# Will this change to a Trainium2 kernel pass its check?

The kernel runs 3 model parts in a row (unet, mamba780, pythia1b) on the 8 cores of one Trainium2 chip. It is written with Tile and Bass and kept as a source tree under src/, which a build step joins into one file. The check builds it, runs it in the instruction-level simulator with the race detector on, and compares the outputs with a reference. The source before the change passes.

## The change

~~~diff
--- a/src/common/project.py
+++ b/src/common/project.py
@@ -1,6 +1,6 @@
 from src.common.exchange import arrival
 ALL = range(10)
-def pieces(k, n, value, cut, width, products):
+def pieces(k, n, value, cut, width, products, aside=None):
     def part(product, chunks, a, b, first, last):
         bank, lhs, rhs, done = product
         for ch in chunks:
@@ -8,7 +8,9 @@
         if last and done is not None:
             mm.then_inc(done, 1)
     k.pe.wait_ge(arrival(k, n, "A"), value)
-    for p in products:
+    for i, p in enumerate(products):
+        if aside and aside[0] == i:
+            aside[1](k)
         part(p, range(8), 0, cut, True, False)
     k.pe.wait_ge(arrival(k, n, "F"), 2 * value)
     for p in products:
--- a/src/mamba/conv.py
+++ b/src/mamba/conv.py
@@ -1,8 +1,7 @@
 from src.common.kernel import ACT, ALU
 TAPS = (3, 4, 0, 1, 2)
 LEFT = 8
-PLACE = (1, 2, 0, 3, 4)
-READY = (2, 3, 1, 7, 8)
+READY = (5, 6, 4, 7, 8)
 def pad(k):
     k.dve.memset(k.sb["gT24"][:], 0.0)
     k.dve.memset(k.sb["uS"][:, :, 0:LEFT], 0.0).then_inc(k.sem("mc.dv"), 1)
@@ -13,7 +12,7 @@
     v.tensor_tensor(k.sb["uS"][:, x, LEFT : LEFT + 384], k.ps[1 + x][:, 0:384], k.sb["Rb"][:], ALU.mult).then_inc(k.sem("mc.dv"), 1)
 def taps(k, x):
     pe, s = k.pe, k.sb
-    pe.wait_ge(k.sem("mc.dv"), 2 + PLACE[x])
+    pe.wait_ge(k.sem("mc.dv"), 2 + x)
     for j in range(4):
         at = LEFT - 3 + j
         mm = pe.matmul(k.ps[1 + x][:, 0:384], s["dg"][:, 4 * TAPS[x] + j], s["uS"][:, x, at : at + 384], start=(j == 0), stop=(j == 3))
--- a/src/mamba/decay.py
+++ b/src/mamba/decay.py
@@ -5,8 +5,8 @@
     s, v, a, dv, ac = k.sb, k.dve, k.act, k.sem("md.dv"), k.sem("md.ac")
     a.wait_ge(k.sem("mp.dv"), 5)
     a.activation(s["na"][:], s["b18"][:, 6:12], ACT.Exp).then_inc(ac, 1)
-    v.wait_ge(k.sem("mj.pe"), 6)
-    v.wait_ge(k.sem("mn.pool"), 1)
+    v.wait_ge(k.sem("mj.pe"), 3)
+    v.wait_ge(k.sem("mn.ac"), 2)
     v.tensor_tensor(blocks(s["dx"][:]), blocks(bank[:, 0:18]), s["rst"][:].unsqueeze(2).to_broadcast([128, 3, 6]), ALU.mult).then_inc(dv, 1)
     v.wait_ge(dv, 1)
     v.tensor_tensor(blocks(s["dx"][:]), blocks(s["dx"][:]), s["b18"][:, 0:6].unsqueeze(1).to_broadcast([128, 3, 6]), ALU.add).then_inc(dv, 1)
@@ -39,13 +39,18 @@
     a.activation(s["er"][:], s["nrl"][:], ACT.Exp, scale=-1.0).then_inc(ac, 1)
     a.activation(s["de"][:], s["de"][:], ACT.Exp).then_inc(ac, 1)
     a.activation(s["et"][:], s["tot"][:], ACT.Exp).then_inc(ac, 1)
-def fades(k, g, bank):
+def factors(k):
+    s, v, dv = k.sb, k.dve, k.sem("md.dv")
+    v.wait_ge(k.sem("md.ac"), 7)
+    v.tensor_tensor(s["f2"][:], s["dt"][:, 0:12], s["de"][:, 0:12], ALU.mult).then_inc(dv, 1)
+    v.wait_ge(dv, 10)
+    v.tensor_tensor(s["f3"][:], s["f2"][:, 0:6], s["et"][:, 6:12], ALU.mult).then_inc(dv, 1)
+def fades(k, g, bank, sem, value):
     s, pe, a, fp, fa = k.sb, k.pe, k.act, k.sem("mf.pe"), k.sem("mf.ac")
     n = 4 if g < 4 else 2
     if g == 0:
-        pe.wait_ge(k.sem("md.dv"), 9)
-    elif g >= 2:
-        pe.wait_ge(fa, 4 * (g - 1))
+        pe.wait_ge(k.sem("md.dv"), 6)
+    pe.wait_ge(k.sem(sem), value)
     pe.matmul(bank[:, 0 : 128 * n], s["eye_bf"][:], s["mask4"][:, 0 : 128 * n], start=True, stop=False)
     for i in range(n):
         q = 4 * g + i
--- a/src/mamba/gate.py
+++ b/src/mamba/gate.py
@@ -1,20 +1,17 @@
 from src.common.kernel import ACT, ALU, BF
 from src.common.turn import columns, turn as turn_blocks
 from src.mamba.config import MINE
-def copy_z(k, c, bank):
+from src.mamba.ssd import CARRIED_DV, INSIDE
+def silu(k, c, bank):
     k.act.wait_ge(k.sem("mj.pe"), 11 - c)
-    k.act.wait_ge(k.sem("mn.pool"), 1)
-    k.act.activation(k.sb["sz"][:, c], bank[:, 0:MINE], ACT.Identity, scale=k.sb["rst"][:, c : c + 1]).then_inc(k.sem("mg.z"), 1)
-def silu(k, c):
-    k.act.wait_ge(k.sem("mg.z"), 3 - c)
-    k.act.activation(k.sb["sz"][:, c], k.sb["sz"][:, c], ACT.Silu).then_inc(k.sem("mg.ac"), 1)
+    k.act.activation(k.sb["sz"][:, c], bank[:, 0:MINE], ACT.Silu, scale=k.sb["rst"][:, c : c + 1]).then_inc(k.sem("mg.ac"), 1)
 def gate(k, c, bank):
     s, v, a = k.sb, k.dve, k.act
-    v.wait_ge(k.sem("ms.pe"), 10 - 2 * c)
+    v.wait_ge(k.sem("ms.pe"), INSIDE[c])
     v.wait_ge(k.sem("mg.ac"), 3 - c)
     y = bank[:, 0:MINE]
     if c:
-        v.wait_ge(k.sem("ms.dv"), 14 - c)
+        v.wait_ge(k.sem("ms.dv"), CARRIED_DV[c])
         v.tensor_tensor(s["ysum"][:, c - 1], y, s["ysum"][:, c - 1], ALU.add).then_inc(k.sem("mg.dv"), 1)
         v.wait_ge(k.sem("mg.dv"), 3 - c)
         y = s["ysum"][:, c - 1]
--- a/src/mamba/norm.py
+++ b/src/mamba/norm.py
@@ -1,9 +1,8 @@
 from src.common.exchange import arrival
 from src.common.kernel import ACT, ALU
-from src.common.roots import by_pool
 from src.mamba.config import CH, CHUNKS, EPS
 GATHER = 4
-SPLIT = (("mn.sqd", range(0, 6)), ("mn.sqa", range(6, 10)))
+SPLIT = (("mn.sqd", range(0, 7)), ("mn.sqa", range(7, 10)))
 def squares(k):
     y, sq = k.sb["yT"], k.sb["sq"]
     for eng in (k.dve, k.act):
@@ -23,11 +22,14 @@
     mm.then_inc(tp, 1)
     v.wait_ge(tp, 1)
     v.tensor_scalar(s["rst"][:], bank[:, 0:3], 1.0 / CH, EPS, ALU.mult, ALU.add).then_inc(dv, 1)
-    k.pool.wait_ge(dv, 1)
-    by_pool(k, s["rst"][:]).then_inc(k.sem("mn.pool"), 1)
+    a, ac, rst = k.act, k.sem("mn.ac"), s["rst"][:]
+    a.wait_ge(dv, 1)
+    a.activation(rst, rst, ACT.Ln).then_inc(ac, 1)
+    a.wait_ge(ac, 1)
+    a.activation(rst, rst, ACT.Exp, scale=-0.5).then_inc(ac, 1)
 def spread(k, bank):
     s, pe, tp = k.sb, k.pe, k.sem("mn.pe")
-    pe.wait_ge(k.sem("mn.pool"), 1)
+    pe.wait_ge(k.sem("mn.ac"), 2)
     for i in range(3):
         mm = pe.matmul(bank[:, 128 * i : 128 * i + 128], s["rst"][:, i : i + 1].to_broadcast([128, 128]), s["eye"][:])
     mm.then_inc(tp, 1)
--- a/src/mamba/plan.py
+++ b/src/mamba/plan.py
@@ -26,9 +26,10 @@
     ("gcol", (P, 17), F32), ("tapc", (P, 20), F32), ("b18", (P, 18), F32), ("skc", (P, 3), F32), ("rst", (P, 3), F32),
     ("dx", (P, 18), F32), ("dl", (P, 18), F32), ("dt", (P, 18), F32), ("da", (P, 18), F32), ("na", (P, 6), F32), ("nrl", (P, 18), F32),
     ("tot", (P, 18), F32), ("er", (P, 18), F32), ("de", (P, 18), F32), ("et", (P, 18), F32), ("ssq", (P, 3), F32),
-    ("rs", (96, 3), F32), ("rs24", (24, 1), F32), ("pickx", (P, 80), F32)])
+    ("rs", (96, 3), F32), ("rs24", (24, 1), F32), ("pickx", (P, 80), F32),
+    ("f2", (P, 12), F32), ("f3", (P, 6), F32)])
 PLAN += pack("UG", 12288, [("pb2", (P, CH), BF)])
-PLAN += pack("MA", 16992, [("rxs", (96, 3, 512), BF)])
+PLAN += pack("MA", 16992, [("rxs", (96, 3, 512), BF), ("vald3", (P, MINE), BF)])
 FIRST = UNET_LOADS
 L_U, L_UX, L_BC, L_BCX, L_Z, L_ZX, L_KP = range(FIRST, FIRST + 7)
 LOADS = FIRST + 7
--- a/src/mamba/proj.py
+++ b/src/mamba/proj.py
@@ -1,14 +1,16 @@
+from src.common.exchange import arrival
 from src.common.project import pieces, whole
 from src.mamba.config import BC, MINE, U
 from src.mamba.norm import GATHER
-def first(k, banks):
+def first(k, banks, aside):
     y, w = k.sb["yT"], k.sb["wub"]
     k.pe.wait_ge(k.sem("mp.w"), 14)
     pieces(k, GATHER, 48, 256, 384, [
-        (bank, lambda ch, at=at: w[:, ch, at : at + 128], lambda ch, a, b: y[:, ch, a:b], k.sem("mj.pe")) for bank, at in zip(banks, (U, BC, BC + 128))])
+        (bank, lambda ch, at=at: w[:, ch, at : at + 128], lambda ch, a, b: y[:, ch, a:b], k.sem("mj.pe")) for bank, at in zip(banks, (U, BC, BC + 128))], (2, aside))
 def dt(k, bank):
     y, w = k.sb["yT"], k.sb["wdt"]
-    k.pe.wait_ge(k.sem("un.y"), 4)
+    for piece, value in (("F", 96), ("B", 48)):
+        k.pe.wait_ge(arrival(k, GATHER, piece), value)
     k.pe.wait_ge(k.sem("mp.w"), 23)
     for i in range(3):
         whole(k, bank[:, 6 * i : 6 * i + 6], lambda ch: y[:, ch, 128 * i : 128 * i + 128], lambda ch: w[:, ch], k.sem("mj.pe"))
--- a/src/mamba/rows.py
+++ b/src/mamba/rows.py
@@ -3,7 +3,7 @@
 from src.common.roots import by_pool
 from src.mamba.config import CH, EPS, INNER, ROWS
 BLOCKS = (2, 1, 0)
-WHO = "ddadaaaaa"
+WHO = "ddaaaaaaa"
 def residual(k):
     s, p = k.sb, k.pool
     p.wait_ge(k.sem("un.y"), 4)
--- a/src/mamba/ssd.py
+++ b/src/mamba/ssd.py
@@ -1,5 +1,8 @@
 from src.common.kernel import ALU, BF
 from src.mamba.config import HEAD, HEADS, MINE
+INSIDE, CARRIED_PE, CARRIED_DV = {2: 5, 1: 8, 0: 9}, {2: 6, 1: 10}, {2: 11, 1: 13}
+FIRST_DV = {2: 6, 1: 8, 0: 10}
+STATE_DV, STATE_PE, COPIED_DV = {2: 5, 1: 7}, {2: 4, 1: 7}, {2: 9, 1: 12}
 def heads(ap):
     return ap.rearrange("p (h e) -> p h e", h=HEADS)
 def over(col, c, n):
@@ -14,8 +17,8 @@
     a.wait_ge(k.sem("ms.pe"), 1)
     a.copy(s["link"][:], bank[:, 0:384]).then_inc(k.sem("ms.ac"), 1)
     v.wait_ge(k.sem("ms.ac"), 1)
-    for c in range(3):
-        v.wait_ge(k.sem("mf.ac"), 6 * c + 6)
+    v.wait_ge(k.sem("mf.ac"), 18)
+    for c in (2, 1, 0):
         e = s["E"][:, 6 * c : 6 * c + 6]
         v.tensor_tensor(e, e, s["link"][:, 128 * c : 128 * c + 128].unsqueeze(1).to_broadcast([128, HEADS, 128]), ALU.mult).then_inc(k.sem("ms.dv"), 1)
 def turn(k):
@@ -31,35 +34,37 @@
     for c in range(2):
         mm = pe.transpose(b5[:, 512 + 128 * c : 640 + 128 * c], s["putT"][:, 128 * c : 128 * c + 128], eye[:])
     mm.then_inc(sp, 1)
+def turned(k, c):
+    b4, b5 = k.ps[4][:].bitcast(BF), k.ps[5][:].bitcast(BF)
+    return heads(b4[:, 512 * c : 512 * c + 384] if c < 2 else b5[:, 0:384])
 def values(k):
     s, v, a, sp, dv = k.sb, k.dve, k.act, k.sem("ms.pe"), k.sem("ms.dv")
-    b4, b5 = k.ps[4][:].bitcast(BF), k.ps[5][:].bitcast(BF)
     a.wait_ge(sp, 3)
-    a.copy(s["put2"][:].rearrange("p c n -> p (c n)"), b5[:, 512:768]).then_inc(k.sem("ms.ac"), 1)
+    a.copy(s["put2"][:].rearrange("p c n -> p (c n)"), k.ps[5][:].bitcast(BF)[:, 512:768]).then_inc(k.sem("ms.ac"), 1)
     v.wait_ge(sp, 2)
-    for c in range(2):
-        v.tensor_tensor(heads(s["vald"][:, c]), heads(b4[:, 512 * c : 512 * c + 384]), over(s["dt"], c, HEAD), ALU.mult).then_inc(dv, 1)
-    v.wait_ge(k.sem("md.ac"), 7)
-    for c in range(2):
-        v.wait_ge(dv, 4 + c)
-        v.tensor_tensor(heads(s["vald2"][:, c]), heads(s["vald"][:, c]), over(s["de"], c, HEAD), ALU.mult).then_inc(dv, 1)
+    v.tensor_tensor(heads(s["vald3"][:]), turned(k, 0), over(s["f3"], 0, HEAD), ALU.mult).then_inc(dv, 1)
+    v.tensor_tensor(heads(s["vald2"][:, 1]), turned(k, 1), over(s["f2"], 1, HEAD), ALU.mult).then_inc(dv, 1)
     v.wait_ge(k.sem("ms.ac"), 2)
-    v.tensor_tensor(heads(s["vald"][:, 2]), heads(b5[:, 0:384]), over(s["dt"], 2, HEAD), ALU.mult).then_inc(dv, 1)
-def states(k, bank1, bank2):
-    s, pe, v, sp, dv = k.sb, k.pe, k.dve, k.sem("ms.pe"), k.sem("ms.dv")
-    pe.wait_ge(dv, 7)
+    v.tensor_tensor(heads(s["vald"][:, 2]), turned(k, 2), over(s["dt"], 2, HEAD), ALU.mult).then_inc(dv, 1)
+def late_values(k, c):
+    s, v, dv = k.sb, k.dve, k.sem("ms.dv")
+    if c == 1:
+        v.tensor_tensor(heads(s["vald2"][:, 0]), turned(k, 0), over(s["f2"], 0, HEAD), ALU.mult).then_inc(dv, 1)
+    v.tensor_tensor(heads(s["vald"][:, c]), turned(k, c), over(s["dt"], c, HEAD), ALU.mult).then_inc(dv, 1)
+def state(k, n, bank):
+    s, pe = k.sb, k.pe
+    pe.wait_ge(k.sem("ms.dv"), STATE_DV[n])
     pe.wait_ge(k.sem("ms.ac"), 2)
-    for c, bank in enumerate((bank1, bank2)):
-        pe.matmul(bank[:, 0:MINE], s["put2"][:, c], s["vald2"][:, c]).then_inc(sp, 1)
-    v.wait_ge(sp, 4)
-    v.tensor_copy(s["S1"][:], bank1[:, 0:MINE]).then_inc(dv, 1)
-    v.tensor_tensor(heads(s["Rb"][:]), heads(bank1[:, 0:MINE]), over(s["et"], 1, HEAD), ALU.mult).then_inc(dv, 1)
-    v.wait_ge(sp, 5)
-    v.wait_ge(dv, 10)
-    v.tensor_tensor(s["S2"][:], s["Rb"][:], bank2[:, 0:MINE], ALU.add).then_inc(dv, 1)
+    terms = ((0, s["vald3"][:]), (1, s["vald2"][:, 1])) if n == 2 else ((0, s["vald2"][:, 0]),)
+    for c, val in terms:
+        mm = pe.matmul(bank[:, 0:MINE], s["put2"][:, c], val, start=(c == 0), stop=(c == n - 1))
+    mm.then_inc(k.sem("ms.pe"), 1)
+def state_copy(k, n, bank):
+    k.dve.wait_ge(k.sem("ms.pe"), STATE_PE[n])
+    k.dve.tensor_copy(k.sb[f"S{n}"][:], bank[:, 0:MINE]).then_inc(k.sem("ms.dv"), 1)
 def inside(k, c, bank):
     s, pe = k.sb, k.pe
-    pe.wait_ge(k.sem("ms.dv"), 8)
+    pe.wait_ge(k.sem("ms.dv"), FIRST_DV[c])
     for m in range(3):
         pe.matmul(bank[:, 128 * m : 128 * m + 128], s["valT"][:, m, 128 * c : 128 * c + 128], s["dskip"][:, m], start=(m == 0), stop=False, skip_group_check=True)
     for h in range(HEADS):
@@ -67,12 +72,9 @@
                        start=False, stop=(h == HEADS - 1), skip_group_check=True)
     mm.then_inc(k.sem("ms.pe"), 1)
 def carried_pe(k, c, bank):
-    k.pe.wait_ge(k.sem("ms.dv"), 11)
-    k.pe.matmul(bank[:, 0:MINE], k.sb["getT"][:, 128 * c : 128 * c + 128], k.sb["S2" if c == 2 else "S1"][:]).then_inc(k.sem("ms.pe"), 1)
+    k.pe.wait_ge(k.sem("ms.dv"), COPIED_DV[c])
+    k.pe.matmul(bank[:, 0:MINE], k.sb["getT"][:, 128 * c : 128 * c + 128], k.sb[f"S{c}"][:]).then_inc(k.sem("ms.pe"), 1)
 def carried_dve(k, c, bank):
-    k.dve.wait_ge(k.sem("ms.pe"), 11 - 2 * c)
+    k.dve.wait_ge(k.sem("ms.pe"), CARRIED_PE[c])
     k.dve.tensor_tensor(heads(k.sb["ysum"][:, c - 1]), heads(bank[:, 0:MINE]), over(k.sb["er"], c, HEAD), ALU.mult).then_inc(k.sem("ms.dv"), 1)
-def carried(k, c, bank):
-    carried_pe(k, c, bank)
-    carried_dve(k, c, bank)
 
--- a/src/schedule.py
+++ b/src/schedule.py
@@ -68,115 +68,121 @@
 def mamba_layer(k, y0):
     b = k.ps
     k.pe.wait_ge(k.sem("pk.ac"), 6)
-    output.turn_rows(k)
     norm.squares(k)
-    proj.first(k, (b[3], b[1], b[2]))
-    proj.dt(k, b[0])
-    norm.sums(k, b[7])
+    output.turn_rows(k, b[5])
+    def aside(k):
+        proj.dt(k, b[0])
+        norm.sums(k, b[7])
+    proj.first(k, (b[3], b[1], b[2]), aside)
+    decay.steps(k, b[0])
+    norm.spread(k, b[6])
+    decay.cumulate(k, b[0])
+    decay.fades(k, 0, b[7], "mn.dv", 1)
+    decay.fades(k, 1, b[0], "md.dv", 8)
+    decay.fades(k, 2, b[6], "mn.dv", 2)
+    m_conv.pad(k)
+    for x in (0, 1, 2):
+        m_conv.scale(k, x)
+    decay.fades(k, 3, b[7], "mf.ac", 4)
+    decay.fades(k, 4, b[0], "mf.ac", 8)
+    decay.factors(k)
+    load_table(k, SILU)
     proj.channels(k, b[4], 128)
-    decay.steps(k, b[0])
+    for x in (0, 1):
+        m_conv.taps(k, x)
+        m_conv.activate(k, x)
+    m_conv.scale(k, 3)
+    k.pe.wait_ge(k.sem("un.y"), 4)
     proj.channels(k, b[5], 256)
-    decay.cumulate(k, b[0])
-    decay.fades(k, 0, b[7])
-    norm.spread(k, b[6])
-    m_conv.pad(k)
-    decay.fades(k, 1, b[0])
-    for x in (2, 0, 1, 3, 4):
-        m_conv.scale(k, x)
-    decay.fades(k, 2, b[7])
-    m_conv.taps(k, 0)
-    decay.fades(k, 3, b[0])
-    m_conv.taps(k, 1)
-    decay.fades(k, 4, b[7])
-    proj.gate(k, b[6], 2, "mn.dv", 2)
-    gate.copy_z(k, 2, b[6])
+    m_conv.scale(k, 4)
     k.pool.wait_ge(k.sem("mj.pe"), 6)
     rows.residual(k)
     output.send_rows(k, y0)
     stream.issue_by(k.pool, k.sem("w.qkv"), pythia.attention(k, "k"))
     rows.repeat(k)
+    k.pe.wait_ge(k.sem("mf.ac"), 16)
+    ssd.link(k, b[7])
     for x in (2, 3, 4):
         m_conv.taps(k, x)
-    load_table(k, SILU)
-    for x in range(5):
         m_conv.activate(k, x)
-    ssd.link(k, b[7])
-    proj.gate(k, b[6], 1, "mg.z", 1)
-    gate.copy_z(k, 1, b[6])
     ssd.turn(k)
     ssd.values(k)
-    k.pe.wait_ge(k.sem("mf.ac"), 16)
-    proj.gate(k, b[6], 0, "mg.z", 2)
-    gate.copy_z(k, 0, b[6])
-    gate.silu(k, 2)
-    k.pe.wait_ge(k.sem("mf.ac"), 18)
-    ssd.states(k, b[7], b[0])
-    for c in (1, 0):
-        gate.silu(k, c)
-    ssd.inside(k, 2, b[4])
-    rows.spread(k, 0, b[1])
-    rows.spread(k, 1, b[2])
-    ssd.carried(k, 2, b[7])
-    gate.gate(k, 2, b[4])
+    proj.gate(k, b[6], 2, "mf.ac", 12)
+    gate.silu(k, 2, b[6])
+    ssd.late_values(k, 1)
+    ssd.state(k, 2, b[0])
+    ssd.state_copy(k, 2, b[0])
+    ssd.inside(k, 2, b[1])
+    ssd.late_values(k, 0)
+    ssd.carried_pe(k, 2, b[2])
+    ssd.carried_dve(k, 2, b[2])
+    ssd.state(k, 1, b[3])
     ssd.inside(k, 1, b[5])
+    ssd.inside(k, 0, b[4])
+    gate.gate(k, 2, b[1])
+    ssd.state_copy(k, 1, b[3])
+    rows.spread(k, 0, b[2], (k.sem("ms.dv"), 11))
+    gate.turn(k, 2, b[6])
+    m_output.partial24(k, b[7])
     ssd.carried_pe(k, 1, b[0])
-    ssd.inside(k, 0, b[3])
-    rows.spread(k, 2, b[1], (k.sem("mr.rx"), 1))
-    gate.turn(k, 2, b[6])
+    k.pe.wait_ge(k.sem("mg.dv"), 1)
+    k.pe.wait_ge(k.sem("mr.rx"), 1)
+    m_output.residual_rows(k, b[1], b[2])
+    proj.gate(k, b[3], 1, "ms.dv", 12)
+    gate.silu(k, 1, b[3])
     ssd.carried_dve(k, 1, b[0])
-    m_output.partial24(k, b[7])
-    k.pe.wait_ge(k.sem("mg.t"), 2)
-    k.pe.wait_ge(k.sem("ms.dv"), 13)
-    m_output.residual_rows(k, b[4], b[6])
     gate.gate(k, 1, b[5])
-    rows.partial_pe(k, 0, b[7], (k.sem("mo.p24"), 1))
-    rows.partial_pe(k, 1, b[5], (k.sem("mg.dv"), 2))
+    m_output.residual_turn(k, b[2])
+    proj.gate(k, b[6], 0, "mg.t", 2)
+    gate.silu(k, 0, b[6])
+    gate.turn(k, 1, b[3])
+    gate.gate(k, 0, b[4])
+    rows.spread(k, 1, b[7], (k.sem("mo.p24"), 1))
+    rows.spread(k, 2, b[1], (k.sem("mo.x"), 3))
+    rows.partial_pe(k, 0, b[0], (k.sem("ms.dv"), 13))
+    rows.copy(k, 0, b[0])
+    gate.turn(k, 0, b[6])
+    load_table(k, SQRT)
+    rows.squares_send(k)
+    rows.partial_pe(k, 1, b[7], (k.sem("mr.rx"), 2))
+    rows.copy(k, 1, b[7])
     p_prep.gains(k)
-    rows.copy(k, 0, b[7])
-    rows.copy(k, 1, b[5])
-    m_output.residual_turn(k, b[0])
-    gate.turn(k, 1, b[1])
-    gate.gate(k, 0, b[3])
-    rows.partial_pe(k, 2, b[4], (k.sem("mo.x"), 3))
-    gate.turn(k, 0, b[2])
-    rows.copy(k, 2, b[4])
-    rows.squares_send(k)
-    rows.partial_pe(k, 3, b[0], (k.sem("mo.x"), 4))
-    rows.copy(k, 3, b[0])
-    load_table(k, SQRT)
-    rows.partial_pe(k, 4, b[3], (k.sem("mg.out"), 3))
-    rows.copy(k, 4, b[3])
 def pythia_layer(k, y1):
     b = k.ps
     k.sp.wait_ge(k.sem("mo.xp"), 1)
     k.sp.wait_ge(k.sem("mg.r24"), 64)
     stream.issue(k, pythia.L_PO, pythia.out(k) + pythia.down(k, 1))
+    k.pe.wait_ge(k.sem("mg.t"), 4)
     m_output.sum24(k, b[6])
+    rows.partial_pe(k, 2, b[2], (k.sem("mo.x"), 4))
+    rows.copy(k, 2, b[2])
+    rows.partial_pe(k, 3, b[5], (k.sem("mg.dv"), 2))
+    rows.copy(k, 3, b[5])
     rows.partial_send(k, 0)
-    rows.partial_pe(k, 5, b[1], (k.sem("mg.t"), 3))
-    rows.copy(k, 5, b[1])
-    rows.partial_send(k, 1)
     p_norm.mean(k, b[6][:, 312:336])
-    rows.partial_pe(k, 6, b[2], (k.sem("mg.t"), 4))
-    rows.copy(k, 6, b[2])
+    rows.partial_pe(k, 4, b[1], (k.sem("mr.rx"), 3))
+    rows.copy(k, 4, b[1])
     rows.squares_scale(k)
     p_norm.variance(k, b[6][:, 336:360])
     load_table(k, EXP)
-    rows.partial_pe(k, 7, b[7], rows.copied(k, 0))
-    rows.partial_pe(k, 8, b[5], rows.copied(k, 1))
+    rows.partial_pe(k, 5, b[3], (k.sem("mg.t"), 3))
+    rows.copy(k, 5, b[3])
+    rows.partial_send(k, 1)
+    rows.partial_pe(k, 6, b[7], rows.copied(k, 1))
+    rows.copy(k, 6, b[7])
+    rows.partial_pe(k, 7, b[0], rows.copied(k, 0))
+    rows.copy(k, 7, b[0])
     p_norm.affine(k, 0, "ha")
     p_norm.affine(k, 1, "hm")
     p_output.begin(k)
-    k.pe.wait_ge(*rows.copied(k, 2))
     for i, out in enumerate((b[4][:, 0:48], b[4][:, 48:96], b[6][:, 0:48])):
         p_qkv.project(k, i, out)
-    rows.copy(k, 7, b[7])
-    rows.copy(k, 8, b[5])
+    rows.partial_pe(k, 8, b[2], rows.copied(k, 2))
+    rows.copy(k, 8, b[2])
     rows.partial_send(k, 2)
     on_rank0_wait(k, "un.rows", GAIN, "y0.ok")
-    k.pe.wait_ge(*rows.copied(k, 3))
+    k.pe.wait_ge(*rows.copied(k, 7))
     p_qkv.finish(k, b[4][:, 0:96], b[6][:, 0:48], b[0])
-    k.pe.wait_ge(*rows.copied(k, 5))
     p_attention.scores(k, b[3], b[1])
     p_attention.softmax(k, b[1])
     ffn.up(k, b[0], range(0, 4))
--- a/src/unet/output.py
+++ b/src/unet/output.py
@@ -13,9 +13,9 @@
     v.wait_ge(o, 2)
     v.scalar_tensor_tensor(s["x1"][:], k.ps[3][:, 0:128], vec[:, BO, 1:2], s["xn1"][:], ALU.add, ALU.add).then_inc(y, 1)
     gather160(k, 4, s["yT"], s["x0"][:, 0:384], s["x1"], CUT, y, 2)
-def turn_rows(k):
+def turn_rows(k, bank):
     pe, v, s, o, y = k.pe, k.dve, k.sb, k.sem("un.o"), k.sem("un.y")
-    bank = k.ps[0][:].bitcast(BF)
+    bank = bank[:].bitcast(BF)
     pe.wait_ge(y, 2)
     turn(k, zip(columns(bank, 5), [*columns(s["x0"][:], 4), s["x1"][:]])).then_inc(o, 1)
     v.wait_ge(o, 3)
~~~

## Review

The change reorders the Mamba and Pythia layers in src/schedule.py. What order do the calls of mamba_layer have before the change, up to line 80?

~~~text
$ cat -n src/schedule.py | sed -n '1,80p'
1	from concourse import mybir
2	from src.common import arena, stream
3	from src.common.exchange import GAIN, PIECES, arrival, on_rank0_wait, sends_done
4	from src.common.kernel import BF
5	from src.common.warm import warm
6	from src.common.tables import EXP, GELU, SILU, SQRT, load_table
7	from src.mamba import conv as m_conv, decay, gate, norm, output as m_output, plan as mamba, prep, proj, rows, ssd
8	from src.pythia import attention as p_attention, ffn, norm as p_norm, output as p_output, plan as pythia, prep as p_prep, qkv as p_qkv
9	from src.unet import attention, conv, load, output, plan as unet
10	from src.unet.config import TAPS
11	def after_sends(k, n, *engs):
12	    for eng in engs:
13	        eng.wait_ge(k.sem(f"agl{n}"), PIECES)
14	def after_gather(k, n, *engs):
15	    for eng in engs:
16	        eng.wait_ge(arrival(k, n, "B"), 16 * (n // 2 + 1))
17	def unet_layer(k):
18	    load.dmas(k)
19	    stream.issue(k, unet.L_C1, unet.taps(k, 1, TAPS[:2]))
20	    q, key = unet.query_key(k, "q"), unet.query_key(k, "k")
21	    load.turn(k)
22	    prep.columns_begin(k)
23	    rows.squares_begin(k)
24	    prep.masks(k)
25	    conv.block1(k)
26	    load.late_dmas(k)
27	    after_gather(k, 0, k.act)
28	    stream.issue_by(k.act, k.sem("w.mo"), mamba.output_loads(k))
29	    prep.dmas(k)
30	    warm(k, 27, k.ps[7])
31	    conv.convolve1(k)
32	    after_gather(k, 0, k.sp)
33	    stream.issue(k, unet.L_C2, unet.taps(k, 2, TAPS) + q[:1])
34	    conv.block2(k)
35	    after_sends(k, 1, k.sp, k.act)
36	    stream.issue(k, unet.L_K, key[:1] + q[1:] + key[1:])
37	    stream.issue_by(k.act, k.sem("w.v"), unet.value(k))
38	    stream.issue_by(k.act, k.sem("w.o"), unet.out(k))
39	    warm(k, 25, k.ps[0])
40	    conv.convolve2(k)
41	    after_sends(k, 1, k.pool)
42	    stream.issue_by(k.pool, k.sem("w.qkv"), pythia.attention(k, "q"))
43	    conv.block3(k)
44	    after_gather(k, 2, k.sp)
45	    stream.issue(k, mamba.L_U, mamba.loads(k))
46	    stream.issue(k, pythia.L_KP, pythia.early(k))
47	    after_gather(k, 2, k.pool)
48	    stream.issue_by(k.pool, k.sem("w.dt"), mamba.dt_loads(k))
49	    stream.issue_by(k.pool, k.sem("w.qkv"), pythia.attention(k, "v"))
50	    prep.columns(k, k.ps[7])
51	    prep.diagonals(k)
52	    warm(k, 24, k.ps[5])
53	    attention.run(k, p_prep.dmas)
54	    conv.send(k, 3, "gB")
55	    prep.gains(k)
56	    k.pe.wait_ge(k.sem("un.h"), 8)
57	    warm(k, 14, k.ps[5])
58	    output.project(k)
59	    prep.late_gains(k)
60	    p_prep.columns(k, k.ps[5])
61	    p_prep.keys(k, (k.ps[0], k.ps[1]), k.ps[7])
62	def mamba_stream(k, y0):
63	    after_gather(k, 4, k.sp)
64	    stream.issue(k, pythia.L_VP, pythia.values(k) + pythia.up(k, 0) + pythia.up(k, 1))
65	    output.own_rows(k, y0)
66	    k.sp.wait_ge(k.sem("mj.pe"), 8)
67	    stream.issue(k, pythia.L_DN0, pythia.down(k, 0))
68	def mamba_layer(k, y0):
69	    b = k.ps
70	    k.pe.wait_ge(k.sem("pk.ac"), 6)
71	    output.turn_rows(k)
72	    norm.squares(k)
73	    proj.first(k, (b[3], b[1], b[2]))
74	    proj.dt(k, b[0])
75	    norm.sums(k, b[7])
76	    proj.channels(k, b[4], 128)
77	    decay.steps(k, b[0])
78	    proj.channels(k, b[5], 256)
79	    decay.cumulate(k, b[0])
80	    decay.fades(k, 0, b[7])
~~~

These lines showed the order before the change up to line 80, and the wait of the stream queue on mj.pe 8 at line 66. The change adds f2, f3 and vald3 to src/mamba/plan.py. Where are those bytes placed, and which tensors lie beside them?

~~~text
$ cat -n src/mamba/plan.py | sed -n '1,75p'
1	from concourse import bass
2	from src.common.arena import pack
3	from src.common.kernel import BF, F32, P
4	from src.mamba.config import BC, CH, CHUNKS, EXTRA, HEADS, LAST, MINE, ROWS, U, WIDTH
5	from src.unet.plan import LOADS as UNET_LOADS
6	KC = CHUNKS + EXTRA
7	PLAN = pack("CONST", 4096, [("tri", (P, 128), F32), ("ones_f", (P, 128), F32), ("mask4", (P, 512), BF), ("mask_f", (P, 512), F32)])
8	PLAN += pack("MW", 0, [("wub", (P, KC, WIDTH), BF), ("wz", (P, KC, MINE), BF), ("wdt", (P, KC, HEADS), BF)])
9	PLAN += pack("CONST", 1632, [("tri_bf", (P, 128), BF), ("dah", (P, 18), BF), ("dal", (P, 18), BF), ("gT24", (P, 3, 32), BF)])
10	PLAN += pack("MO", 0, [("wor", (P, 3, CH), BF)])
11	PLAN += pack("UG", 0, [("rx", (ROWS, 3, CH), BF), ("r24", (96, 2, CH), BF), ("link", (P, 384), BF), ("put2", (P, 2, 128), BF), ("pb", (P, 2, CH), BF),
12	                       ("ssg24", (LAST, 8), F32), ("ssr", (96, 8, 3), F32)])
13	PLAN += pack("UG", 9216, [("yb", (P, 3, 512), BF)])
14	PLAN += pack("UG", 15360, [("p24", (96, 512), BF)])
15	PLAN += pack("MA", 7680, [("rb", (P, 3, CH), BF)])
16	PLAN += pack("UA", 6400, [
17	    ("E", (P, 18, 128), BF), ("vald", (P, 3, MINE), BF), ("vald2", (P, 2, MINE), BF), ("S1", (P, MINE), BF), ("S2", (P, MINE), BF),
18	    ("ysum", (P, 2, MINE), F32)])
19	PLAN += pack("UA", 19456, [("wcol", (P, 10), BF), ("pick", (P, 80), BF)])
20	PLAN += pack("UA", 2560, [("xrow", (LAST, CH), BF), ("xres", (P, 12, LAST), BF)])
21	PLAN += pack("MA", 0, [("sq", (P, CHUNKS, 384), BF)])
22	PLAN += pack("MA", 0, [("sz", (P, 3, MINE), BF), ("mg", (P, 3, MINE), BF), ("gT", (P, 3, 384), BF), ("sqj", (P, MINE), BF)])
23	PLAN += pack("MA", 7680, [("Rb", (P, 384), F32), ("uS", (P, 5, 392), BF), ("valT", (P, 3, 384), BF), ("putT", (P, 384), BF), ("getT", (P, 384), BF)])
24	PLAN += pack("MA", 16992, [
25	    ("dg", (P, 20, 128), BF), ("dskip", (P, 3, 128), BF), ("mvrow", (17, 128), BF), ("trow", (4, 640), BF), ("brow3", (1, 18), BF),
26	    ("gcol", (P, 17), F32), ("tapc", (P, 20), F32), ("b18", (P, 18), F32), ("skc", (P, 3), F32), ("rst", (P, 3), F32),
27	    ("dx", (P, 18), F32), ("dl", (P, 18), F32), ("dt", (P, 18), F32), ("da", (P, 18), F32), ("na", (P, 6), F32), ("nrl", (P, 18), F32),
28	    ("tot", (P, 18), F32), ("er", (P, 18), F32), ("de", (P, 18), F32), ("et", (P, 18), F32), ("ssq", (P, 3), F32),
29	    ("rs", (96, 3), F32), ("rs24", (24, 1), F32), ("pickx", (P, 80), F32)])
30	PLAN += pack("UG", 12288, [("pb2", (P, CH), BF)])
31	PLAN += pack("MA", 16992, [("rxs", (96, 3, 512), BF)])
32	FIRST = UNET_LOADS
33	L_U, L_UX, L_BC, L_BCX, L_Z, L_ZX, L_KP = range(FIRST, FIRST + 7)
34	LOADS = FIRST + 7
35	def _rows(dst, src):
36	    by = src.rearrange("(r q) n -> r q n", q=160)
37	    return [(dst[:, 0:8], src.rearrange("(r q) n -> q r n", q=160)[0:128])] + [(dst[:, 8 + h], by[:, 128 + h : 160 : 2]) for h in range(2)]
38	def _extra(dst, src):
39	    last = src[1408:1440].rearrange("(c h) n -> c h n", h=2)
40	    return [(dst[:, 10], src[1280:1408]), (dst[0:96, 11], src[1440:1536]), (dst[0:16, 12:14], last)]
41	def loads(k):
42	    wub, w = k.sb["wub"], {x: k.ins[f"mamba780_w_{x}"] for x in "zu"}
43	    mine = w["u"][:, bass.ds(k.rank(k.sp) * MINE, MINE)]
44	    out = []
45	    for dst, src in ((wub[:, :, U:BC], mine), (wub[:, :, BC:WIDTH], w["u"][:, 3072:3328]), (k.sb["wz"], w["z"])):
46	        out += [_rows(dst, src[0:1280]), _extra(dst, src)]
47	    return out
48	def dt_loads(k):
49	    dst, src = k.sb["wdt"], k.ins["mamba780_w_dt"]
50	    return _rows(dst, src[0:1280]) + _extra(dst, src)
51	def output_loads(k):
52	    by = k.ins["mamba780_w_o"].rearrange("(m p) n -> p m n", p=128)
53	    return [(k.sb["wor"][:, m], by[:, m]) for m in range(3)]
54	def vectors(k):
55	    s, ins = k.sb, {x: k.ins[f"mamba780_{x}"] for x in ("g_a", "taps", "dt_bias", "a_log", "skip", "g_o")}
56	    g, r = ins["g_a"], s["mvrow"]
57	    by = g[0:1280].rearrange("(r q) -> r q", q=160)
58	    out = [(r[0:8, :], by[:, 0:128], False)]
59	    out += [(r[8 + h : 9 + h, :].rearrange("o (r c) -> o r c", r=8), by[:, 128 + h : 160 : 2].unsqueeze(0), True) for h in range(2)]
60	    out += [(r[10:11, :], g[1280:1408].unsqueeze(0), False), (r[11:12, 0:96], g[1440:1536].unsqueeze(0), False)]
61	    out += [(r[12 + h : 13 + h, 0:16], g[1408 + h : 1440 : 2].unsqueeze(0), True) for h in range(2)]
62	    out += [(r[14:17, :], ins["g_o"].rearrange("(m p) -> m p", p=128), False)]
63	    mine = ins["taps"][:, bass.ds(k.rank(k.act) * MINE, MINE)]
64	    out += [(s["trow"][:, 0:384], mine, False), (s["trow"][:, 384:640], ins["taps"][:, 3072:3328], False)]
65	    return out + [(s["brow3"][:, 6 * i : 6 * i + 6], ins[x].unsqueeze(0), False) for i, x in enumerate(("dt_bias", "a_log", "skip"))]
~~~

The plan showed that dg spans MA bytes 16992 to 22112 (20 x 128 x 2), rxs 16992 to 20064, so vald3 lies at 20064 to 20832, the dg blocks 12 to 14, if pack adds no gaps. How does pack align and place tensors?

~~~text
$ cat -n src/common/arena.py | sed -n '1,50p'
1	from contextlib import contextmanager
2	from src.common.kernel import BF, F32, P
3	BASE, END = 16640, 229344
4	SIZES = dict(CONST=8192, UW=33280, UG=23040, UA=19968, MO=9216, PK=49152, MA=27648, MW=29696, YT=7680, SPARE=4832)
5	START, _at = {}, BASE
6	for _name, _size in SIZES.items():
7	    START[_name] = _at
8	    _at += _size
9	assert _at <= END and not any(x % 256 for x in START.values()), START
10	def pack(region, byte, tensors):
11	    rows = []
12	    for name, shape, dtype in tensors:
13	        size = 2 if dtype == BF else 4
14	        for n in shape[1:]:
15	            size *= n
16	        rows.append((name, shape, dtype, region, byte))
17	        byte += (size + 31) // 32 * 32
18	    assert byte <= SIZES[region], (region, name, byte)
19	    return rows
20	def place(k, plan):
21	    for name, shape, dtype, region, byte in plan:
22	        k.sb[name] = k.nc.alloc_sbuf_tensor_at(name, list(shape), dtype, offset=START[region] + byte)
23	def banks(k):
24	    for i in range(8):
25	        k.ps[i] = k.nc.alloc_psum_tensor(f"bank{i}", [P, 512], F32)
26	@contextmanager
27	def section(k, name, ready=(), engines=("pe", "act", "dve", "pool", "sp")):
28	    k.sb.touched, k.ps.touched, done = frozenset(), frozenset(), {}
29	    with k.tc.tile_critical(name=name, done=done):
30	        yield
31	        tiles = [t[:] for t in (*(k.sb[n] for n in sorted(k.sb.touched)), *(k.ps[i] for i in sorted(k.ps.touched)))]
32	        for e in engines:
33	            fin = k.sem(f"{name}.{e}")
34	            getattr(k, e).nop().then_inc(fin, 1)
35	            done[(fin, 1)] = tiles
36	        for sem, tensors in ready:
37	            done[(k.sem(sem), 1)] = [t[:] for t in tensors]
~~~

The change replaces states, values and carried in src/mamba/ssd.py. What did the old functions wait on, and what do link and turn use that the diff does not print?

~~~text
$ cat -n src/mamba/ssd.py | sed -n '1,80p'
1	from src.common.kernel import ALU, BF
2	from src.mamba.config import HEAD, HEADS, MINE
3	def heads(ap):
4	    return ap.rearrange("p (h e) -> p h e", h=HEADS)
5	def over(col, c, n):
6	    return col[:, HEADS * c : HEADS * c + HEADS].unsqueeze(2).to_broadcast([128, HEADS, n])
7	def link(k, bank):
8	    s, pe, a, v = k.sb, k.pe, k.act, k.dve
9	    pe.wait_ge(k.sem("mc.ac"), 2)
10	    for c in range(3):
11	        t = slice(128 * c, 128 * c + 128)
12	        mm = pe.matmul(bank[:, t], s["putT"][:, t], s["getT"][:, t])
13	    mm.then_inc(k.sem("ms.pe"), 1)
14	    a.wait_ge(k.sem("ms.pe"), 1)
15	    a.copy(s["link"][:], bank[:, 0:384]).then_inc(k.sem("ms.ac"), 1)
16	    v.wait_ge(k.sem("ms.ac"), 1)
17	    for c in range(3):
18	        v.wait_ge(k.sem("mf.ac"), 6 * c + 6)
19	        e = s["E"][:, 6 * c : 6 * c + 6]
20	        v.tensor_tensor(e, e, s["link"][:, 128 * c : 128 * c + 128].unsqueeze(1).to_broadcast([128, HEADS, 128]), ALU.mult).then_inc(k.sem("ms.dv"), 1)
21	def turn(k):
22	    s, pe, sp = k.sb, k.pe, k.sem("ms.pe")
23	    b4, b5, eye = k.ps[4][:].bitcast(BF), k.ps[5][:].bitcast(BF), s["eye_bf"]
24	    pe.wait_ge(k.sem("mc.ac"), 5)
25	    for c in range(3):
26	        for m in range(3):
27	            dst = (b4[:, 512 * c : 512 * c + 384] if c < 2 else b5[:, 0:384])[:, 128 * m : 128 * m + 128]
28	            mm = pe.transpose(dst, s["valT"][:, m, 128 * c : 128 * c + 128], eye[:])
29	        if c == 1:
30	            mm.then_inc(sp, 1)
31	    for c in range(2):
32	        mm = pe.transpose(b5[:, 512 + 128 * c : 640 + 128 * c], s["putT"][:, 128 * c : 128 * c + 128], eye[:])
33	    mm.then_inc(sp, 1)
34	def values(k):
35	    s, v, a, sp, dv = k.sb, k.dve, k.act, k.sem("ms.pe"), k.sem("ms.dv")
36	    b4, b5 = k.ps[4][:].bitcast(BF), k.ps[5][:].bitcast(BF)
37	    a.wait_ge(sp, 3)
38	    a.copy(s["put2"][:].rearrange("p c n -> p (c n)"), b5[:, 512:768]).then_inc(k.sem("ms.ac"), 1)
39	    v.wait_ge(sp, 2)
40	    for c in range(2):
41	        v.tensor_tensor(heads(s["vald"][:, c]), heads(b4[:, 512 * c : 512 * c + 384]), over(s["dt"], c, HEAD), ALU.mult).then_inc(dv, 1)
42	    v.wait_ge(k.sem("md.ac"), 7)
43	    for c in range(2):
44	        v.wait_ge(dv, 4 + c)
45	        v.tensor_tensor(heads(s["vald2"][:, c]), heads(s["vald"][:, c]), over(s["de"], c, HEAD), ALU.mult).then_inc(dv, 1)
46	    v.wait_ge(k.sem("ms.ac"), 2)
47	    v.tensor_tensor(heads(s["vald"][:, 2]), heads(b5[:, 0:384]), over(s["dt"], 2, HEAD), ALU.mult).then_inc(dv, 1)
48	def states(k, bank1, bank2):
49	    s, pe, v, sp, dv = k.sb, k.pe, k.dve, k.sem("ms.pe"), k.sem("ms.dv")
50	    pe.wait_ge(dv, 7)
51	    pe.wait_ge(k.sem("ms.ac"), 2)
52	    for c, bank in enumerate((bank1, bank2)):
53	        pe.matmul(bank[:, 0:MINE], s["put2"][:, c], s["vald2"][:, c]).then_inc(sp, 1)
54	    v.wait_ge(sp, 4)
55	    v.tensor_copy(s["S1"][:], bank1[:, 0:MINE]).then_inc(dv, 1)
56	    v.tensor_tensor(heads(s["Rb"][:]), heads(bank1[:, 0:MINE]), over(s["et"], 1, HEAD), ALU.mult).then_inc(dv, 1)
57	    v.wait_ge(sp, 5)
58	    v.wait_ge(dv, 10)
59	    v.tensor_tensor(s["S2"][:], s["Rb"][:], bank2[:, 0:MINE], ALU.add).then_inc(dv, 1)
60	def inside(k, c, bank):
61	    s, pe = k.sb, k.pe
62	    pe.wait_ge(k.sem("ms.dv"), 8)
63	    for m in range(3):
64	        pe.matmul(bank[:, 128 * m : 128 * m + 128], s["valT"][:, m, 128 * c : 128 * c + 128], s["dskip"][:, m], start=(m == 0), stop=False, skip_group_check=True)
65	    for h in range(HEADS):
66	        mm = pe.matmul(bank[:, HEAD * h : HEAD * h + HEAD], s["E"][:, 6 * c + h], s["vald"][:, c, HEAD * h : HEAD * h + HEAD],
67	                       start=False, stop=(h == HEADS - 1), skip_group_check=True)
68	    mm.then_inc(k.sem("ms.pe"), 1)
69	def carried_pe(k, c, bank):
70	    k.pe.wait_ge(k.sem("ms.dv"), 11)
71	    k.pe.matmul(bank[:, 0:MINE], k.sb["getT"][:, 128 * c : 128 * c + 128], k.sb["S2" if c == 2 else "S1"][:]).then_inc(k.sem("ms.pe"), 1)
72	def carried_dve(k, c, bank):
73	    k.dve.wait_ge(k.sem("ms.pe"), 11 - 2 * c)
74	    k.dve.tensor_tensor(heads(k.sb["ysum"][:, c - 1]), heads(bank[:, 0:MINE]), over(k.sb["er"], c, HEAD), ALU.mult).then_inc(k.sem("ms.dv"), 1)
75	def carried(k, c, bank):
76	    carried_pe(k, c, bank)
77	    carried_dve(k, c, bank)
~~~

The change alters waits of conv taps. Which waits guard the uS, Rb, valT and bank accesses in src/mamba/conv.py?

~~~text
$ cat -n src/mamba/conv.py | sed -n '1,50p'
1	from src.common.kernel import ACT, ALU
2	TAPS = (3, 4, 0, 1, 2)
3	LEFT = 8
4	PLACE = (1, 2, 0, 3, 4)
5	READY = (2, 3, 1, 7, 8)
6	def pad(k):
7	    k.dve.memset(k.sb["gT24"][:], 0.0)
8	    k.dve.memset(k.sb["uS"][:, :, 0:LEFT], 0.0).then_inc(k.sem("mc.dv"), 1)
9	def scale(k, x):
10	    v = k.dve
11	    v.wait_ge(k.sem("mn.dv"), 2)
12	    v.wait_ge(k.sem("mj.pe"), READY[x])
13	    v.tensor_tensor(k.sb["uS"][:, x, LEFT : LEFT + 384], k.ps[1 + x][:, 0:384], k.sb["Rb"][:], ALU.mult).then_inc(k.sem("mc.dv"), 1)
14	def taps(k, x):
15	    pe, s = k.pe, k.sb
16	    pe.wait_ge(k.sem("mc.dv"), 2 + PLACE[x])
17	    for j in range(4):
18	        at = LEFT - 3 + j
19	        mm = pe.matmul(k.ps[1 + x][:, 0:384], s["dg"][:, 4 * TAPS[x] + j], s["uS"][:, x, at : at + 384], start=(j == 0), stop=(j == 3))
20	    mm.then_inc(k.sem("mc.pe"), 1)
21	def activate(k, x):
22	    a, s = k.act, k.sb
23	    out = s["putT"][:] if x == 0 else s["getT"][:] if x == 1 else s["valT"][:, x - 2]
24	    a.wait_ge(k.sem("mc.pe"), 1 + x)
25	    a.activation(out, k.ps[1 + x][:, 0:384], ACT.Silu).then_inc(k.sem("mc.ac"), 1)
~~~

The change moves the dt projection inside the first pieces. Which counts of mj.pe do the projections add, and which waits does src/mamba/proj.py hold?

~~~text
$ cat -n src/mamba/proj.py | sed -n '1,50p'
1	from src.common.project import pieces, whole
2	from src.mamba.config import BC, MINE, U
3	from src.mamba.norm import GATHER
4	def first(k, banks):
5	    y, w = k.sb["yT"], k.sb["wub"]
6	    k.pe.wait_ge(k.sem("mp.w"), 14)
7	    pieces(k, GATHER, 48, 256, 384, [
8	        (bank, lambda ch, at=at: w[:, ch, at : at + 128], lambda ch, a, b: y[:, ch, a:b], k.sem("mj.pe")) for bank, at in zip(banks, (U, BC, BC + 128))])
9	def dt(k, bank):
10	    y, w = k.sb["yT"], k.sb["wdt"]
11	    k.pe.wait_ge(k.sem("un.y"), 4)
12	    k.pe.wait_ge(k.sem("mp.w"), 23)
13	    for i in range(3):
14	        whole(k, bank[:, 6 * i : 6 * i + 6], lambda ch: y[:, ch, 128 * i : 128 * i + 128], lambda ch: w[:, ch], k.sem("mj.pe"))
15	def channels(k, bank, at):
16	    whole(k, bank[:, 0:384], lambda ch: k.sb["wub"][:, ch, U + at : U + at + 128], lambda ch: k.sb["yT"][:, ch], k.sem("mj.pe"))
17	def gate(k, bank, i, sem, value):
18	    y, w = k.sb["yT"], k.sb["wz"]
19	    k.pe.wait_ge(k.sem(sem), value)
20	    whole(k, bank[:, 0:MINE], lambda ch: y[:, ch, 128 * i : 128 * i + 128], lambda ch: w[:, ch], k.sem("mj.pe"))
~~~

The reordered output calls partial24, residual_rows, residual_turn and sum24 use several banks. Which waits and counts does src/mamba/output.py hold?

~~~text
$ cat -n src/mamba/output.py | sed -n '1,80p'
1	from src.common.exchange import to_all
2	from src.common.kernel import ALU, AXIS, BF
3	from src.common.roots import by_act
4	from src.common.turn import columns, turn
5	from src.mamba.config import EPS, INNER, LAST
6	def residual_rows(k, bank_a, bank_b):
7	    s, a = k.sb, k.act
8	    wide, fold, x = bank_a[:].bitcast(BF), bank_b[:].bitcast(BF), s["xrow"]
9	    rows = columns(wide[0:LAST], 8) + columns(fold[0:LAST], 2)
10	    turn(k, [(dst, s["yT"][:, ch, 384 - LAST : 384]) for ch, dst in enumerate(rows)]).then_inc(k.sem("mo.xp"), 1)
11	    by = x[:, 0:1280].rearrange("p (r q) -> p r q", q=160)
12	    a.wait_ge(k.sem("mo.xp"), 1)
13	    a.copy(by[:, :, 0:128], wide[0:LAST, 0:1024].rearrange("p (r q) -> p r q", q=128))
14	    for h in range(2):
15	        a.copy(by[:, :, 128 + h : 160 : 2], fold[0:LAST, 128 * h : 128 * h + 128].rearrange("p (r c) -> p r c", r=8)).then_inc(k.sem("mo.x"), 1)
16	    a.wait_ge(k.sem("mo.x"), 2)
17	    a.copy(x[:, 1280:1536], x[:, 0:256]).then_inc(k.sem("mo.x"), 1)
18	def residual_turn(k, bank):
19	    s, pe, a, x = k.sb, k.pe, k.act, k.sb["xrow"]
20	    turned = bank[:].bitcast(BF)[:, 0 : 12 * LAST]
21	    pe.wait_ge(k.sem("mo.x"), 3)
22	    turn(k, zip(columns(turned, 12, LAST), columns(x[:], 12))).then_inc(k.sem("mo.xp"), 1)
23	    a.wait_ge(k.sem("mo.xp"), 2)
24	    a.copy(s["xres"][:].rearrange("p c t -> p (c t)"), turned).then_inc(k.sem("mo.x"), 1)
25	def partial24(k, bank):
26	    s, pe, a, p = k.sb, k.pe, k.act, k.pool
27	    pe.wait_ge(k.sem("w.mo"), 16 * 3)
28	    pe.wait_ge(k.sem("mg.t"), 1)
29	    for m in range(3):
30	        for n in range(3):
31	            mm = pe.matmul(bank[32 * n : 32 * n + 32, :], s["gT24"][:, m], s["wor"][:, m, 512 * n : 512 * n + 512], start=(m == 0), stop=(m == 2),
32	                           tile_position=(0, 32 * n))
33	    mm.then_inc(k.sem("mo.pe24"), 1)
34	    a.wait_ge(k.sem("mo.pe24"), 1)
35	    a.copy(s["p24"][:], bank[0:96, :]).then_inc(k.sem("mo.p24"), 1)
36	    here, sent = k.sem("mg.r24"), k.sem("mg.l")
37	    p.wait_ge(k.sem("mg.sq"), 1)
38	    to_all(k, s["ssg24"][:].unsqueeze(2), s["ssq"][128 - LAST : 128, 2:3], "R p i -> S p R i", here, sent)
39	    p.wait_ge(k.sem("mo.p24"), 1)
40	    for n in range(3):
41	        to_all(k, s["r24"][:, :, 512 * n : 512 * n + 512], s["p24"][32 * n : 32 * n + LAST, :], "R (h a) c -> S (R a) h c", here, sent, h=2)
42	def sum24(k, bank):
43	    s, pe, v, dv = k.sb, k.pe, k.dve, k.sem("mo.dv24")
44	    bank_s = bank[:, 12 * LAST : 13 * LAST]
45	    pe.wait_ge(k.sem("mg.r24"), 64)
46	    for ch in range(12):
47	        for h in range(2):
48	            mm = pe.matmul(bank[:, LAST * ch : LAST * ch + LAST], s["r24"][:, h, 128 * ch : 128 * ch + 128], s["pick"][0:96, 32 + 24 * h : 56 + 24 * h],
49	                           start=(h == 0), stop=(h == 1))
50	    mm.then_inc(k.sem("mo.pe24"), 1)
51	    v.wait_ge(k.sem("mg.r24"), 64)
52	    v.tensor_reduce(s["rs24"][:], s["ssg24"][:], AXIS.X, ALU.add).then_inc(dv, 1)
53	    v.wait_ge(dv, 1)
54	    v.tensor_scalar(s["dgs"][:], s["eye"][0:LAST, 0:LAST], s["rs24"][:], None, ALU.mult).then_inc(dv, 1)
55	    pe.wait_ge(dv, 2)
56	    pe.matmul(bank_s, s["ones_f"][0:LAST, :], s["dgs"][:]).then_inc(k.sem("mo.pe24"), 1)
57	    v.wait_ge(k.sem("mo.pe24"), 3)
58	    v.tensor_scalar(s["rsb"][:], bank_s, 1.0 / INNER, EPS, ALU.mult, ALU.add).then_inc(dv, 1)
59	    by_act(k, s["rsb"][:], dv, 3, k.sem("mo.rs"), 1)
60	    v.wait_ge(dv, 4)
61	    y = bank[:, 0 : 12 * LAST].rearrange("p (c t) -> p c t", t=LAST)
62	    v.tensor_tensor(s["xf"][:], y, s["rsb"][:].unsqueeze(1).to_broadcast([128, 12, LAST]), ALU.mult).then_inc(dv, 1)
63	    v.wait_ge(dv, 5)
64	    v.wait_ge(k.sem("mo.x"), 4)
65	    v.tensor_tensor(s["xT"][:, 0:12], s["xf"][:], s["xres"][:], ALU.add).then_inc(dv, 1)
~~~

Open hazards: (a) out and down(1) loads, issued after mo.xp 1 and mg.r24 64, against proj.gate 1 and 0, which now follow residual_rows and still read yT and wz; (b) vald3 over dg; (c) f3, whose count md.dv 11 DVE does not await. Which bytes do wdown and pwo take?

~~~text
$ cat -n src/pythia/plan.py | sed -n '1,75p'
1	from src.common.arena import pack
2	from src.common.kernel import BF, F32, P
3	from src.mamba.plan import L_KP, LOADS as MAMBA_LOADS
4	from src.pythia.config import CHUNKS, HEAD, NROWS, OWN, TOK, UP
5	PLAN = pack("PK", 0, [("kT", (P, 2, TOK, 128), BF), ("pwq", (P, CHUNKS, HEAD), BF), ("pwk", (P, CHUNKS, HEAD), BF), ("pwv", (P, CHUNKS, HEAD), BF),
6	                      ("vp", (P, TOK, HEAD), BF)])
7	PLAN += pack("MA", 0, [("kp", (P, TOK, HEAD), BF)])
8	PLAN += pack("UW", 0, [("wup", (P, CHUNKS, 128 * UP), BF)])
9	PLAN += [("wdown", (P, UP, 2048), BF, "MW", 0), ("pwo", (P, 2, 2048), BF, "MW", 32768)]
10	PLAN += pack("SPARE", 3584, [("prow", (NROWS, 128), BF), ("pcol", (P, NROWS), F32), ("rot", (64, 64), BF)])
11	PLAN += pack("UA", 1280, [("y2row", (TOK, 2048), BF)])
12	PLAN += pack("UA", 6400, [
13	    ("xT", (P, CHUNKS, TOK), BF), ("ha", (P, CHUNKS, TOK), BF), ("hm", (P, CHUNKS, TOK), BF), ("pgain", (P, 4, CHUNKS, TOK), BF), ("pt1", (P, CHUNKS, TOK), BF),
14	    ("xf", (P, OWN, TOK), F32), ("xsq", (P, OWN, TOK), BF), ("xh", (P, OWN, TOK), BF), ("rsb", (P, TOK), F32), ("lnm", (P, TOK), F32), ("lnr", (P, TOK), F32),
15	    ("dgs", (TOK, TOK), F32), ("qk", (P, 2, 2, TOK), BF), ("vT", (P, 2, TOK), F32), ("prod", (P, 2, TOK), F32), ("sS", (P, TOK), F32),
16	    ("pe1", (TOK, 130), BF), ("pT", (P, TOK), BF), ("dg2", (TOK, 2, TOK), F32), ("rp", (P, 2, TOK), F32), ("mixT", (P, 2, TOK), BF),
17	    ("upb", (P, UP, TOK), F32), ("hid", (P, UP, TOK), BF), ("eye8", (P, 128), BF)])
18	PLAN += pack("MA", 0, [("rv", (P, 8, 2 * TOK), F32), ("po", (P, CHUNKS, TOK), F32), ("ysl", (P, 2, TOK), F32),
19	                          ("y2s", (TOK, HEAD), BF), ("smx", (TOK, 4), F32)])
20	L_VP, L_UP0, L_UP1, L_DN0, L_PO, L_DN1 = range(MAMBA_LOADS, MAMBA_LOADS + 6)
21	def _thirds(dst, src, cuts):
22	    return [(dst[:, a:b], src[:, a:b]) for a, b in zip(cuts, cuts[1:])]
23	def _rows(x):
24	    return x.rearrange("(k p) n -> p k n", p=128)
25	def early(k):
26	    past = k.ins["pythia1b_k_past"].rearrange("b o s e -> s (b o) e")
27	    return [_thirds(k.sb["kp"], past, (0, 8, 16, 24))]
28	def attention(k, names):
29	    return [(k.sb[f"pw{x}"][:], _rows(k.ins[f"pythia1b_w_{x}"])) for x in names]
30	def values(k):
31	    return [_thirds(k.sb["vp"], k.ins["pythia1b_v_past"].rearrange("b o s e -> s (b o) e"), (0, 8, 16, 24))]
32	def up(k, half):
33	    cuts = (0, 3, 6, 8) if half == 0 else (8, 11, 14, 16)
34	    return [_thirds(k.sb["wup"], _rows(k.ins["pythia1b_w_up"]), cuts)]
35	def down(k, half):
36	    cuts = (0, 2, 3, 4) if half == 0 else (4, 6, 7, 8)
37	    return [_thirds(k.sb["wdown"], _rows(k.ins["pythia1b_w_down"]), cuts)]
38	def out(k):
39	    o, w = _rows(k.ins["pythia1b_w_o"]), k.sb["pwo"]
40	    return [[(w[:, 0], o[:, 0]), (w[:, 1, 0:1024], o[:, 1, 0:1024]), (w[:, 1, 1024:2048], o[:, 1, 1024:2048])]]
~~~

Hazard (a) also needs the queue. Does stream.issue add a wait of its own before a load, which could order the out and down loads after the gate projections?

~~~text
$ cat -n src/common/stream.py | sed -n '1,50p'
1	RING = 8
2	TURN = 48
3	def ring(k, i):
4	    return k.sem(f"w{i % RING}")
5	def loaded(k, i):
6	    return ring(k, i), TURN * (i // RING + 1)
7	def issue(k, first, loads):
8	    for i, parts in enumerate(loads, first):
9	        assert len(parts) == 3
10	        if i >= RING:
11	            k.sp.wait_ge(ring(k, i), TURN * (i // RING))
12	        for dst, src in parts:
13	            k.sp.dma_start(out=dst, in_=src).then_inc(ring(k, i), 16)
14	def issue_by(eng, sem, parts):
15	    for dst, src in parts:
16	        eng.dma_start(out=dst, in_=src).then_inc(sem, 16)
~~~

The size of wub and wz hangs on KC, WIDTH and MINE. Which values do the Mamba constants have?

~~~text
$ cat -n src/mamba/config.py | sed -n '1,30p'
1	POS, BLOCKS, CH, INNER, STATE = 384, 3, 1536, 3072, 128
2	HEADS, HEAD = 6, 64
3	MINE = HEADS * HEAD
4	LAST = 24
5	ROWS = 16
6	CHUNKS = 10
7	EXTRA = 4
8	FOLD = ((0, 10, 128), (1, 11, 96), (8, 12, 16), (9, 13, 16))
9	U, BC, WIDTH = 0, 384, 640
10	EPS = 1e-5
11	MASK = -(2.0**100)
12	EIGHT = ("core_a", "core_b", "hbm")
13	SHARD = {f"mamba780_{x}": (None, EIGHT) for x in ("w_z", "w_dt")}
14	SHARD |= {"mamba780_w_o": (EIGHT, None)}
15	SHARD |= {f"mamba780_{x}": (EIGHT,) for x in ("dt_bias", "a_log", "skip", "g_o")}
~~~

The place of yT is set in the unet plan. At which region and offset does yT lie?

~~~text
$ cat -n src/unet/plan.py | sed -n '1,75p'
1	from concourse import bass
2	from src.common.kernel import BF, F32, P
3	from src.unet.config import CHUNKS, MINE, POS
4	PLAN = [
5	    ("eye", (P, 128), F32, "CONST", 0),
6	    ("groups", (P, 512), BF, "CONST", 512),
7	    ("groups_f", (P, 512), F32, "UA", 14944),
8	    ("eye_bf", (P, 128), BF, "CONST", 2560),
9	    ("ones_bf", (P, 128), BF, "CONST", 2816),
10	    ("wc1", (P, CHUNKS, 3, MINE), BF, "UW", 0),
11	    ("wc2", (P, CHUNKS, 3, MINE), BF, "UW", 9600),
12	    ("wq", (P, CHUNKS, 192), BF, "UW", 19200),
13	    ("wk", (P, CHUNKS, 192), BF, "UW", 23040),
14	    ("wv", (P, CHUNKS, MINE), BF, "UW", 26880),
15	    ("wo", (P, CHUNKS, MINE), BF, "UW", 30080),
16	    ("gA", (P, CHUNKS, POS), BF, "UG", 0),
17	    ("gB", (P, CHUNKS, POS), BF, "UG", 10240),
18	    ("xt", (P, 4, MINE), BF, "UA", 0),
19	    ("x0", (P, 512), BF, "UA", 1280),
20	    ("x1", (P, 128), BF, "UA", 2304),
21	    ("xn0", (P, 512), F32, "UA", 2560),
22	    ("xn1", (P, 128), F32, "UA", 4608),
23	    ("h0", (P, 512), BF, "UA", 5120),
24	    ("h1", (P, 128), BF, "UA", 6144),
25	    ("vrow", (16, MINE), BF, "UA", 6400),
26	    ("vrow4", (16, 128), BF, "UA", 6720),
27	    ("vec", (P, 11, 2), F32, "UA", 6976),
28	    ("gn_st", (P, 12), F32, "UA", 7072),
29	    ("gn_mv", (P, 4), F32, "UA", 7136),
30	    ("gn_gm", (P, 4), F32, "UA", 7168),
31	    ("gn_hi", (P, 4), BF, "CONST", 1536),
32	    ("gn_lo", (P, 4), BF, "CONST", 1568),
33	    ("gn_ms", (P, 2), F32, "CONST", 1600),
34	    ("gn_sc", (P, 2), F32, "UA", 7200),
35	    ("gn_bi", (P, 2), F32, "UA", 7232),
36	    ("brow", (4, 128), BF, "UA", 7264),
37	    ("brv", (1, MINE), BF, "UA", 7520),
38	    ("bcol", (P, 4), F32, "UA", 7840),
39	    ("bvb", (P, MINE), F32, "UA", 7872),
40	    ("q0", (P, 512), BF, "UA", 8512),
41	    ("k0", (P, 512), BF, "UA", 9536),
42	    ("qs", (P, 256), BF, "UA", 10560),
43	    ("ks", (P, 512), BF, "UA", 11072),
44	    ("v0", (P, 4, MINE), BF, "UA", 12096),
45	    ("negm", (P, 3, 4), BF, "UA", 13376),
46	    ("mrow", (P, 512), BF, "UA", 13408),
47	    ("mrowc", (P, 256), BF, "UA", 14432),
48	    ("rec0", (P, 512), F32, "UA", 14944),
49	    ("rec1", (P, 128), F32, "UA", 16992),
50	    ("inv64", (P, 128), BF, "CONST", 3072),
51	    ("warm", (P, 512), BF, "MA", 26496),
52	    ("neghalf", (P, 128), F32, "CONST", 3456),
53	    ("pt", (P, 2, 4, 512), BF, "UG", 0),
54	    ("ptc", (P, 4, 512), BF, "MA", 12288),
55	    ("yT", (P, CHUNKS, 384), BF, "YT", 0),
56	]
57	L_C1, L_C2, L_Q, L_K, L_QS, L_KS = 0, 2, 5, 6, 7, 8
58	LOADS = 9
59	def _rows(dst, src):
60	    by = src.rearrange("(r q) n -> r q n", q=160)
61	    return [(dst[:, 0:8], src.rearrange("(r q) n -> q r n", q=160)[0:128])] + [(dst[:, 8 + h], by[:, 128 + h : 160 : 2]) for h in range(2)]
62	def taps(k, c, js):
63	    return [_rows(k.sb[f"wc{c}"][:, :, j], k.ins[f"unet_w_c{c}"][j]) for j in js]
64	def query_key(k, x):
65	    dst, src, odd = k.sb[f"w{x}"], k.ins[f"unet_w_{x}"], k.rank(k.sp) % 2
66	    return [_rows(dst[:, :, 0:128], src[:, bass.ds(odd * 192, 128)]), _rows(dst[:, :, 128:192], src[:, 128:192])]
67	def value(k):
68	    dst, src, odd = k.sb["wv"], k.ins["unet_w_v"], k.rank(k.act) % 2
69	    return _rows(dst[:, :, 0:128], src[:, bass.ds(odd * 192, 128)]) + _rows(dst[:, :, 128:160], src[:, bass.ds(odd * 32 + 128, 32)])
70	def out(k):
71	    src, wo = k.ins["unet_w_o"], k.sb["wo"]
72	    by = src.rearrange("(k q) n -> q k n", q=320)
73	    last = src.rearrange("(k q) n -> k q n", q=320)[:, 128:192].rearrange("k (x h) n -> k x (h n)", h=2)
74	    return [(wo[:, 0:8:2], by[0:128]), (wo[:, 1:8:2], by[192:320]), (wo[:, 8:10].rearrange("p h n -> p (h n)"), last)]
~~~

Placement: wub is 17920 bytes, wz runs to 28672, yT starts at 29696; wdown(1) takes 16384 to 32768 and pwo 32768 to 40960, so hazard (a) overlaps wz and yT; no added wait in stream.issue covers the gates. Hazard (a) needs the old order of the gate projections against residual_rows. Where do the old lines 80 to 149 put proj.gate 1 and 0?

~~~text
$ cat -n src/schedule.py | sed -n '80,149p'
80	    decay.fades(k, 0, b[7])
81	    norm.spread(k, b[6])
82	    m_conv.pad(k)
83	    decay.fades(k, 1, b[0])
84	    for x in (2, 0, 1, 3, 4):
85	        m_conv.scale(k, x)
86	    decay.fades(k, 2, b[7])
87	    m_conv.taps(k, 0)
88	    decay.fades(k, 3, b[0])
89	    m_conv.taps(k, 1)
90	    decay.fades(k, 4, b[7])
91	    proj.gate(k, b[6], 2, "mn.dv", 2)
92	    gate.copy_z(k, 2, b[6])
93	    k.pool.wait_ge(k.sem("mj.pe"), 6)
94	    rows.residual(k)
95	    output.send_rows(k, y0)
96	    stream.issue_by(k.pool, k.sem("w.qkv"), pythia.attention(k, "k"))
97	    rows.repeat(k)
98	    for x in (2, 3, 4):
99	        m_conv.taps(k, x)
100	    load_table(k, SILU)
101	    for x in range(5):
102	        m_conv.activate(k, x)
103	    ssd.link(k, b[7])
104	    proj.gate(k, b[6], 1, "mg.z", 1)
105	    gate.copy_z(k, 1, b[6])
106	    ssd.turn(k)
107	    ssd.values(k)
108	    k.pe.wait_ge(k.sem("mf.ac"), 16)
109	    proj.gate(k, b[6], 0, "mg.z", 2)
110	    gate.copy_z(k, 0, b[6])
111	    gate.silu(k, 2)
112	    k.pe.wait_ge(k.sem("mf.ac"), 18)
113	    ssd.states(k, b[7], b[0])
114	    for c in (1, 0):
115	        gate.silu(k, c)
116	    ssd.inside(k, 2, b[4])
117	    rows.spread(k, 0, b[1])
118	    rows.spread(k, 1, b[2])
119	    ssd.carried(k, 2, b[7])
120	    gate.gate(k, 2, b[4])
121	    ssd.inside(k, 1, b[5])
122	    ssd.carried_pe(k, 1, b[0])
123	    ssd.inside(k, 0, b[3])
124	    rows.spread(k, 2, b[1], (k.sem("mr.rx"), 1))
125	    gate.turn(k, 2, b[6])
126	    ssd.carried_dve(k, 1, b[0])
127	    m_output.partial24(k, b[7])
128	    k.pe.wait_ge(k.sem("mg.t"), 2)
129	    k.pe.wait_ge(k.sem("ms.dv"), 13)
130	    m_output.residual_rows(k, b[4], b[6])
131	    gate.gate(k, 1, b[5])
132	    rows.partial_pe(k, 0, b[7], (k.sem("mo.p24"), 1))
133	    rows.partial_pe(k, 1, b[5], (k.sem("mg.dv"), 2))
134	    p_prep.gains(k)
135	    rows.copy(k, 0, b[7])
136	    rows.copy(k, 1, b[5])
137	    m_output.residual_turn(k, b[0])
138	    gate.turn(k, 1, b[1])
139	    gate.gate(k, 0, b[3])
140	    rows.partial_pe(k, 2, b[4], (k.sem("mo.x"), 3))
141	    gate.turn(k, 0, b[2])
142	    rows.copy(k, 2, b[4])
143	    rows.squares_send(k)
144	    rows.partial_pe(k, 3, b[0], (k.sem("mo.x"), 4))
145	    rows.copy(k, 3, b[0])
146	    load_table(k, SQRT)
147	    rows.partial_pe(k, 4, b[3], (k.sem("mg.out"), 3))
148	    rows.copy(k, 4, b[3])
149	def pythia_layer(k, y1):
~~~

The old order had both gate projections (lines 104, 109) before residual_rows (130), so mo.xp 1 covered them; the new one does not. Does the check report a race between the loads of pwo or wdown and the late gate projections?

## Verdict

1. The change reorders the Mamba layer; proj.gate 1 and 0 now follow residual_rows on PE.
2. Memory: wub takes 14 x 640 x 2 = 17920 bytes of MW, wz runs from there to 28672, yT starts at 29696 (arena.py 4). Pythia's down(1) writes 16384 to 32768 and pwo 32768 to 40960 (pythia/plan.py 9), so they cover wz and yT.
3. Before: gate projections (schedule.py 104, 109) preceded residual_rows (130), so SP's waits on mo.xp 1 and mg.r24 64 covered their reads.
4. Now: mo.xp 1 is raised before both. mg.r24 follows p24 and ssq of block 2 (mamba/output.py 37 to 41). stream.issue waits on the ring of earlier loads. Nothing read orders SP after mj.pe 10 or 11. This likely fires and weighs most.
5. Counts agree: mj.pe gives dt 3, banks 3, 1, 2 at 4 to 6, channels 7 and 8; ms.dv and ms.pe match the new tables. No cycle was found on the lines read.
6. vald3 covers dg blocks 12 to 14, read by taps 0; DVE waits ms.pe 2, later on PE. Closed.
7. Open: f3 (md.dv 11) has no direct DVE wait, though later DVE counts come back through PE. load_table was not read.

Forecast: data race.

## The check

~~~text
tile_stack_unet_mamba780_pythia1b.py: 39 modules, 1895 lines
E   concourse.bass_interp.WorkerRaceCondition: Worker process crashed during simulation: 1 (exit code 1), 3 (exit code 1), 4 (exit code 1), 6 (exit code 1), 7 (exit code 1)
E   Worker 1 raised bass_rust.RaceCondition: Single-core race (core 0)
E   WRITE(timed_kernel/pwo_224) without proper synchronization with prior op READ(timed_kernel/yT_144) which is PE instruction #1141, but this WRITE is only synchronized with PE instructions through #1114. The current op is SDMA packets on HWDGE queue of SP (qSPDynamicHW) engines 0,1,2,3,4,5,6,7,8,9,10,11,12,13,14,15 (#63 on engine 0).
E   Prior Instruction I-2518 :  PE Matmult out=[dt.float32@bank6_set:[[512, 128], [1, 384]]] in=[dt.bfloat16@timed_kernel/wz_150_set+1536:[[5376, 128], [1, 384]], dt.bfloat16@timed_kernel/yT_144_set+1536:[[3840, 128], [1, 128]]] start_tensor_calc=False stop_tensor_calc=False tile_size=(128, 128) tile_position=(0, 0)  layer=timed_kernel
E   Current Instruction I-2584 :  SP DMACopy wait:S[w4]>=96 out=[dt.bfloat16@timed_kernel/pwo_224_set:[[4096, 128], [1, 2048]]] in=[dt.bfloat16@pythia1b_w_o_set:[[2048, 128], [1, 2048]]] queue=qSPDynamicHW mode=Copy oob_is_err=True cce_op=AluOpType.bypass single_packet=False ant_dge_precooked=True  update:S[w4]+=16 layer=timed_kernel
E   Prior READ AP: PhysicalAccessPattern(ap=[[3840, 128], [1, 128]], offset=1536, dtype=dt.bfloat16, dynamic_ap_info=None, memref='timed_kernel/yT_144', memsetref='timed_kernel/yT_144_set', shape_register=None, bass_ap=None)
E   Current WRITE AP: PhysicalAccessPattern(ap=[[4096, 128], [1, 2048]], offset=0, dtype=dt.bfloat16, dynamic_ap_info=None, memref='timed_kernel/pwo_224', memsetref='timed_kernel/pwo_224_set', shape_register=None, bass_ap=None)
E   Shadow view of prior READ:1342
E   Shadow view of current WRITE:1921
E   Prior Instruction Traceback:
E     File "test_sim_stack_unet_mamba780_pythia1b.py", line 1161, in test_tile_stack_unet_mamba780_pythia1b
E       _rtest()
E     File "test_sim_stack_unet_mamba780_pythia1b.py", line 867, in test_tile_stack_unet_mamba780_pythia1b
E       _ret = tile_stack_unet_mamba780_pythia1b_kernel(tc, ins, outs)
E     File "src/main.py:9, in tile_stack_unet_mamba780_pythia1b_kernel
E       schedule__run(common_kernel__Kernel(tc, ins, outs))
E     File "src/schedule.py:229, in schedule__run
E       schedule__mamba_layer(k, y0)
E     File "src/schedule.py:136, in schedule__mamba_layer
E       mamba_proj__gate(k, b[6], 0, "mg.t", 2)
E     File "src/mamba/proj.py:22, in mamba_proj__gate
E       common_project__whole(k, bank[:, 0:mamba_config__MINE], lambda ch: y[:, ch, 128 * i : 128 * i + 128], lambda ch: w[:, ch], k.sem("mj.pe"))
E     File "src/common/project.py:23, in common_project__whole
E       mm = k.pe.matmul(bank, lhs(ch), rhs(ch), start=(ch == 0), stop=(ch == 9))
E   Current Instruction Traceback:
E     File "test_sim_stack_unet_mamba780_pythia1b.py", line 1161, in test_tile_stack_unet_mamba780_pythia1b
E       _rtest()
E     File "test_sim_stack_unet_mamba780_pythia1b.py", line 867, in test_tile_stack_unet_mamba780_pythia1b
E       _ret = tile_stack_unet_mamba780_pythia1b_kernel(tc, ins, outs)
E     File "src/main.py:9, in tile_stack_unet_mamba780_pythia1b_kernel
E       schedule__run(common_kernel__Kernel(tc, ins, outs))
E     File "src/schedule.py:230, in schedule__run
E       schedule__pythia_layer(k, y1)
E     File "src/schedule.py:154, in schedule__pythia_layer
E       common_stream__issue(k, pythia_plan__L_PO, pythia_plan__out(k) + pythia_plan__down(k, 1))
E     File "src/common/stream.py:13, in common_stream__issue
E       k.sp.dma_start(out=dst, in_=src).then_inc(common_stream__ring(k, i), 16)
E   caused by RuntimeError: in instruction I-2584: OpDebugInfo(OpDebugInfoData { op_name: None, tensorizer_id: None, filename: Some("tile_stack_unet_mamba780_pythia1b.py"), lineno: Some(186), bass_funcname: Some("common_stream__issue"), kernel_name: Some("test_tile_stack_unet_mamba780_pythia1b:timed_kernel"), 
E   (The other workers' errors are in this exception's `raised`, and on stderr.)
1 failed
~~~

## Finding the cause

The check confirmed the race: the pwo load of SP is ordered with PE up to instruction 1114, while the gate projection of block 0 reads yT at instruction 1141. Does a wait of SP on the last mj.pe count, in place of mo.xp 1, remove it?

The message names the write of pwo by the SP queue (src/schedule.py 154) against the read of yT by proj.gate for block 0 (line 136). pwo starts at MW offset 32768, inside yT, which starts at 29696; wdown's second half ends at 32768 and covers wz. SP waits for mo.xp 1, raised by residual_rows, and for mg.r24 64. Before the change residual_rows stood after every gate projection on PE, so mo.xp 1 covered their reads. The change moved proj.gate 1 and 0 after residual_rows and left the SP wait as it was. mj.pe reaches 11 with the projection of block 0 (3 of dt, 3 of first, 2 of channels, 3 of gate), and PE passes residual_rows before that.

~~~diff
--- a/src/schedule.py
+++ b/src/schedule.py
@@ -149,7 +149,7 @@
     p_prep.gains(k)
 def pythia_layer(k, y1):
     b = k.ps
-    k.sp.wait_ge(k.sem("mo.xp"), 1)
+    k.sp.wait_ge(k.sem("mj.pe"), 11)
     k.sp.wait_ge(k.sem("mg.r24"), 64)
     stream.issue(k, pythia.L_PO, pythia.out(k) + pythia.down(k, 1))
     k.pe.wait_ge(k.sem("mg.t"), 4)
~~~

The check should pass. SP issues the pwo and wdown loads after PE's last read of yT and wz, and PE does not need these loads before mj.pe 11. A report on f3 in DVE would be the likeliest remaining failure.

~~~text
tile_stack_unet_mamba780_pythia1b.py: 39 modules, 1895 lines
E   concourse.bass_interp.WorkerRaceCondition: Worker process crashed during simulation: 1 (exit code 1), 2 (exit code 1), 3 (exit code 1), 4 (exit code 1), 5 (exit code 1), 6 (exit code 1), 7 (exit code 1), 8 (exit code 1)
E   Worker 1 raised bass_rust.RaceCondition: Multi-core race on timed_kernel/rb_166: prior op issued by core 0, current op issued by core 1 (detected on core 0)
E   WRITE(timed_kernel/rb_166) without proper synchronization with prior op READ(timed_kernel/getT_186) which is core 0 PE instruction #1104, but this WRITE is only synchronized with core 0 PE instructions through #1103.
E   Prior Instruction I-2455 :  PE Matmult wait:S[ms_dv]>=12 out=[dt.float32@bank0_set:[[512, 128], [1, 384]]] in=[dt.bfloat16@timed_kernel/S1_170_set:[[384, 128], [1, 384]], dt.bfloat16@timed_kernel/getT_186_set+128:[[384, 128], [1, 128]]] start_tensor_calc=True stop_tensor_calc=True tile_size=(128, 128) tile_position=(0, 0)  update:S[ms_pe]++1 layer=timed_kernel
E   Current Instruction I-2652 :  PL RemoteDMABroadcastHostgenTriggerAnt wait:S[mr_ea]>=1 out=[dt.bfloat16@timed_kernel/rb_166_set+3072:[[4608, 128], [1, 1536]]] in=[dt.bfloat16@timed_kernel/pb_161_set:[[3072, 128], [1, 1536]]] contiguous_bytes=3072 remote_sem=209 remote_sem_name=mr_r0 local_sem_update=SyncUpdate(sync_type='semaphore', id=210, ant_name='mr_l', update_mode='sem-add-imm', update_value=16, update_reg=None) src_stride_d=4194304 src_stride_i=262144 src_stride_j=0 dst_stride_s=4194304 dst_stride_i=262144 dst_stride_j=0 dim_i=16 dim_j=1 dst_shared=False cce=0 cce_dtype=0 replica_group_size=8 port_peer_only=False  layer=timed_kernel
E   Prior READ AP: PhysicalAccessPattern(ap=[[384, 128], [1, 128]], offset=128, dtype=dt.bfloat16, dynamic_ap_info=None, memref='timed_kernel/getT_186', memsetref='timed_kernel/getT_186_set', shape_register=None, bass_ap=None)
E   Current WRITE AP: PhysicalAccessPattern(ap=[[4608, 16], [1, 1536]], offset=76800, dtype=dt.bfloat16, dynamic_ap_info=None, memref='timed_kernel/rb_166', memsetref='timed_kernel/rb_166_set', shape_register=None, bass_ap=None)
E   Shadow view of prior READ:1571
E   Shadow view of current WRITE:1980
E   Prior Instruction Traceback:
E     File "test_sim_stack_unet_mamba780_pythia1b.py", line 1161, in test_tile_stack_unet_mamba780_pythia1b
E       _rtest()
E     File "test_sim_stack_unet_mamba780_pythia1b.py", line 867, in test_tile_stack_unet_mamba780_pythia1b
E       _ret = tile_stack_unet_mamba780_pythia1b_kernel(tc, ins, outs)
E     File "src/main.py:9, in tile_stack_unet_mamba780_pythia1b_kernel
E       schedule__run(common_kernel__Kernel(tc, ins, outs))
E     File "src/schedule.py:229, in schedule__run
E       schedule__mamba_layer(k, y0)
E     File "src/schedule.py:127, in schedule__mamba_layer
E       mamba_ssd__carried_pe(k, 1, b[0])
E     File "src/mamba/ssd.py:76, in mamba_ssd__carried_pe
E       k.pe.matmul(bank[:, 0:mamba_config__MINE], k.sb["getT"][:, 128 * c : 128 * c + 128], k.sb[f"S{c}"][:]).then_inc(k.sem("ms.pe"), 1)
E   Current Instruction Traceback:
E     File "test_sim_stack_unet_mamba780_pythia1b.py", line 1161, in test_tile_stack_unet_mamba780_pythia1b
E       _rtest()
E     File "test_sim_stack_unet_mamba780_pythia1b.py", line 867, in test_tile_stack_unet_mamba780_pythia1b
E       _ret = tile_stack_unet_mamba780_pythia1b_kernel(tc, ins, outs)
E     File "src/main.py:9, in tile_stack_unet_mamba780_pythia1b_kernel
E       schedule__run(common_kernel__Kernel(tc, ins, outs))
E     File "src/schedule.py:230, in schedule__run
E       schedule__pythia_layer(k, y1)
E     File "src/schedule.py:161, in schedule__pythia_layer
E       mamba_rows__partial_send(k, 0)
E     File "src/mamba/rows.py:57, in mamba_rows__partial_send
E       common_exchange__deal(k, k.sb["rb"][:, mamba_rows__BLOCKS[j]], src, "R (S a) c -> S (R a) c", k.sem(f"mr.r{j}"), k.sem("mr.l"))
E     File "src/common/exchange.py:7, in common_exchange__deal
E       return k.pool.remote_dma_broadcast_einops(dst, src, remote_sem=arrived, local_sem=local, rearrange=pattern)
E     File "concourse/bass.py", line 830, in remote_dma_broadcast_einops
E   (The other workers' errors are in this exception's `raised`, and on stderr.)
1 failed
~~~

The race on yT is no longer the one named, so the first cure likely holds; the check now names a remote write of rb against PE's read of getT by carried_pe. Does putting carried_pe 1 before partial24 order the two?

The message names core 1's send of block 2 into core 0's rb (src/mamba/rows.py 57) against core 0's read of getT in carried_pe 1 (src/schedule.py 127). rb block 2 spans MA 13824 to 16896 (7680 + 2 x 3072 to 7680 + 3 x 3072). getT starts at 16224 (7680 + 1536 + 3936 + 2304 + 768). A sender waits for mg.r24 64, so it knows a peer only up to its send of p24, which follows partial24 on PE; the message gives instruction 1103 as known and 1104 as the read. The old schedule had carried_pe 1 before partial24; the change placed it behind. DVE raises ms.dv 12 in state_copy 1 before it raises mg.t 1 in gate.turn 2, so the earlier place adds no longer wait.

~~~diff
--- a/src/schedule.py
+++ b/src/schedule.py
@@ -123,8 +123,8 @@
     ssd.state_copy(k, 1, b[3])
     rows.spread(k, 0, b[2], (k.sem("ms.dv"), 11))
     gate.turn(k, 2, b[6])
+    ssd.carried_pe(k, 1, b[0])
     m_output.partial24(k, b[7])
-    ssd.carried_pe(k, 1, b[0])
     k.pe.wait_ge(k.sem("mg.dv"), 1)
     k.pe.wait_ge(k.sem("mr.rx"), 1)
     m_output.residual_rows(k, b[1], b[2])
~~~

The check should pass: the read of getT is then PE work ahead of partial24 and known to every sender through mg.r24, and the ms.pe counts stay as they are because partial24 does not increment ms.pe.

~~~text
tile_stack_unet_mamba780_pythia1b.py: 39 modules, 1895 lines
Relative error of output 0 in the simulator: 2.766e-03
Relative error of output 1 in the simulator: 4.553e-03
Relative error of output 2 in the simulator: 5.439e-03
1 passed
~~~

The fix was run again with one part left out at a time (lines of the changed kernel):
- src/schedule.py:126: needed; without it: E   concourse.bass_interp.DeadlockException: Deadlock detected!
- src/schedule.py:127: needed; without it: E   concourse.bass_interp.WorkerRaceCondition: Worker process crashed during simulation: 5 (exit code 1)
- src/schedule.py:152: needed; without it: E   concourse.bass_interp.WorkerRaceCondition: Worker process crashed during simulation: 2 (exit code 1), 3 (exit code 1), 4 (exit code 1), 5 (exit code 1), 6 (exit code 1), 7 (exit code 1), 8 (exit c

## Why

The changed src/schedule.py had two data races, each an overwrite not ordered after a PE read. SP loaded pwo, which overlaps yT, after mo.xp 1 and mg.r24 64, but proj.gate 1 and 0 now followed residual_rows, which raises mo.xp 1; the first run named block 0's read. With SP waiting for mj.pe 11, the second run named a peer's send into rb against carried_pe 1 reading getT, now behind partial24. Swapping those two calls passed; leaving out the SP edit brought a race back.

The verdict held, but the first try's forecast of a pass missed that rb block 2 overlaps getT, read by PE instruction 1104, while the send was ordered only through 1103.

In these runs, the named overwrites raced when the reads followed the PE work behind the awaited counts, and held when those counts covered the reads.

Read before the verdict: src/schedule.py:1-80, src/mamba/plan.py:1-75, src/common/arena.py:1-50, src/mamba/ssd.py:1-80, src/mamba/conv.py:1-50, src/mamba/proj.py:1-50, src/mamba/output.py:1-80, src/pythia/plan.py:1-75, src/common/stream.py:1-50, src/mamba/config.py:1-30, src/unet/plan.py:1-75, src/schedule.py:80-149.
